# Will this change to a Trainium2 kernel pass its check?

The kernel runs 3 model parts in a row (fnetl, yuan, dsdec) on the 8 cores of one Trainium2 chip. It is written with Tile and Bass and kept as a source tree under src/, which a build step joins into one file. The check builds it, runs it in the instruction-level simulator with the race detector on, and compares the outputs with a reference. The source before the change passes.

## The change

~~~diff
--- a/src/dsdec/loads.py
+++ b/src/dsdec/loads.py
@@ -15,11 +15,9 @@
     return Load(place, kit.arena[place], kit.arena[place][:], kit.ins[name][:, :, :].rearrange("(k p) h e -> p k (h e)", k=KC))
 def first(kit):
     a, ins, out = kit.arena, kit.ins, []
-    for b in (2, 0, 1):
-        out += sequence(kit, b)
-    out += angles(kit) + [latent(kit, "WUK", "dsdec_w_uk"), latent(kit, "WUV", "dsdec_w_uv")]
-    out += layout.load(kit, "WQ3", "dsdec_w_q") + layout.load(kit, "WKV", "dsdec_w_kv")
-    return out + [Load("GCR", a["GCR"], a["GCR"][:, :], ins["dsdec_g_c"][:].unsqueeze(0).to_broadcast([3, 512]))]
+    out += sequence(kit, 2) + sequence(kit, 0) + angles(kit) + [latent(kit, "WUK", "dsdec_w_uk")]
+    out += layout.load(kit, "WQ3", "dsdec_w_q") + layout.load(kit, "WKV", "dsdec_w_kv") + sequence(kit, 1)
+    return out + [latent(kit, "WUV", "dsdec_w_uv"), Load("GCR", a["GCR"], a["GCR"][:, :], ins["dsdec_g_c"][:].unsqueeze(0).to_broadcast([3, 512]))]
 def rest(kit):
     a, ins = kit.arena, kit.ins
     out = layout.paired(layout.load(kit, "WG3", "dsdec_w_gate", 4), layout.load(kit, "WU3", "dsdec_w_up", 4))
--- a/src/fnetl/loads.py
+++ b/src/fnetl/loads.py
@@ -13,6 +13,6 @@
         for place, name in (("CD", "fnetl_cos_d"), ("SD", "fnetl_sin_d")):
             rows = ins[name][:, :].rearrange("(k p) f -> p k f", k=KP)
             out.append(Load(f"{place}{k}", a[place], a[place][:, k : k + 2, :], rows[:, k : k + 2, :]))
-    out += [constants.load_of(kit, "TABF", constants.tables())] + layout.load(kit, "WU1", "fnetl_w_m0up", 2)
+    out += layout.load(kit, "WU1", "fnetl_w_m0up", 2) + [constants.load_of(kit, "TABF", constants.tables())]
     return out + layout.load(kit, "WD1", "fnetl_w_m0down", 2)
 
--- a/src/fnetl/stage_ffn.py
+++ b/src/fnetl/stage_ffn.py
@@ -7,8 +7,7 @@
 GELU, ALU = mybir.ActivationFunctionType.Gelu_apprx_tanh, mybir.AluOpType
 ALL = 8 * HALF
 BIAS_BANK = 7
-EVEN_BANKS, AHEAD = (5, 6, 7, 0, 1, 2, 3, 4), 4
-FIRST_FOLDS = 4
+EVEN_BANKS, AHEAD = (5, 6, 7, 0, 1, 2, 3, 4), 6
 def residual(kit):
     nc, a, dve, pool = kit.nc, kit.arena, kit.dve, kit.pool
     both = a["STAT"][:, 0:KD]
@@ -83,25 +82,26 @@
 def even_up(kit):
     nc, a, pe, act, dve = kit.nc, kit.arena, kit.pe, kit.act, kit.dve
     with kit.section("fnetl_even_up") as s:
-        folds = FoldHalves(kit, ("WK", range(KD)), ("WQ", range(FIRST_FOLDS)))
-        up(kit, EVEN, (4, 5, 6, 7), lambda m: folds.steps(3))
-        kit.stream.feed(until="WV", after=(pe, 3))
+        folds = FoldHalves(kit, ("WK", range(KD)))
+        up(kit, EVEN, (4, 5, 6, 7), lambda m: folds.steps(2))
+        kit.stream.feed(until="WQ", after=(pe, 3))
         nc.scalar.preload_act_table_set(norm.TABLES)
         s.ends_all(pe, act)
         s.last()
         s.ends(pe, *a.get("IN1", "WU1"))
-        s.ends(act, *a.get("H1", "STAT", "WK", "WQ", "FOLD", "YGA"))
-        s.ends(dve, *a.get("YGA", "WK", "WQ", "FOLD"))
-def even_down_ahead(kit):
-    for m in range(0, AHEAD, 2):
+        s.ends(act, *a.get("H1", "STAT", "WK", "FOLD", "YGA"))
+        s.ends(dve, *a.get("YGA", "WK", "FOLD"))
+def even_down_ahead(kit, first, last):
+    for m in range(first, last, 2):
         pair = (m, m + 1)
-        down_products(kit, EVEN, pair, [kit.arena.bank(EVEN_BANKS[n], ALL) for n in pair])
+        kit.pe.tick(down_products(kit, EVEN, pair, [kit.arena.bank(EVEN_BANKS[n], ALL) for n in pair])[-1])
 def even_down(kit):
     a, pe, act, dve = kit.arena, kit.pe, kit.act, kit.dve
     with kit.section("fnetl_even_down") as s:
-        folds = FoldHalves(kit, ("WQ", range(FIRST_FOLDS, KD)))
-        down(kit, s, EVEN, EVEN_BANKS, made=AHEAD, meanwhile=lambda m: folds.steps(1))
-        kit.stream.feed(until="UP1:0", after=(pe, 2))
+        folds = FoldHalves(kit, ("WQ", range(KD)))
+        folds.steps(2)
+        down(kit, s, EVEN, EVEN_BANKS, made=AHEAD, meanwhile=lambda m: folds.steps(2))
+        kit.stream.feed(until="UP0:1", after=(pe, 1))
         s.ends_all(pe, act, dve)
         s.last()
         s.ends(pe, *a.get("H1", "WD1"))
--- a/src/fnetl/stage_norm.py
+++ b/src/fnetl/stage_norm.py
@@ -14,10 +14,10 @@
     with kit.section("fnetl_norm") as s:
         full = summed(kit, s, ODD, "SUM0", (0, 1))
         banks, sums = [[a.bank(bank, 4 * HALF)] for bank in (0, 1)], [a.bank(bank, HALF) for bank in (2, 3)]
-        count, rate = norm.centered(kit, full, banks, sums, vec(kit, "fnetl_g_b0"), tokens=HALF, meanwhile=lambda: stage_ffn.even_down_ahead(kit))
+        count, rate = norm.centered(kit, full, banks, sums, vec(kit, "fnetl_g_b0"), tokens=HALF, meanwhile=lambda: stage_ffn.even_down_ahead(kit, 0, 4))
         act.hold(nc.vector, count)
         dve.chain()
-        enter.run(kit, s, a["CV"][:, :, :HALF], rate, a.bank(4, HALF))
+        enter.run(kit, s, a["CV"][:, :, :HALF], rate, a.bank(4, HALF), lambda: stage_ffn.even_down_ahead(kit, 4, stage_ffn.AHEAD))
         s.last()
         s.ends(pe, *a.get("CB", "IDF", "X1R", "VB", "SQ", "SQ2", "ONES_B", "H1", "WD1"))
         s.ends(act, *a.get("VB", "VS", "CV", "SQ", "LNR", "Y0T", "EPS", "SQ2"))
--- a/src/fnetl/stage_rows.py
+++ b/src/fnetl/stage_rows.py
@@ -8,7 +8,7 @@
 def partial(kit):
     nc, a = kit.nc, kit.arena
     with kit.section("fnetl_dft") as s:
-        kit.stream.feed(until="TABF")
+        kit.stream.feed(until="WU1:0")
         rank = nc.scalar.partition_id()
         rows = kit.ins["fnetl_x"][bass.ds(rank // 2 * (2 * ROWS), 2 * ROWS), :].rearrange("(w p) f -> p w f", w=2)
         kit.stream.aside(nc.scalar, [constants.own_masks(kit, rank * 128), Load("XH", a["XH"], a["XH"][:], rows)], 0)
@@ -24,7 +24,7 @@
 def run(kit):
     nc, a, pe, act, dve, pool = kit.nc, kit.arena, kit.pe, kit.act, kit.dve, kit.pool
     with kit.section("fnetl_rows") as s:
-        kit.stream.feed(until="WU1:1", after=(pool, pool.tick(nc.gpsimd.nop())))
+        kit.stream.feed(until="TABF", after=(pool, pool.tick(nc.gpsimd.nop())))
         banks, full = dft.whole_sums(kit, s, lambda: constants.turn_vectors(kit, 5))
         count, rate = norm.centered(kit, full, banks, [a.bank(4, 80), a.bank(7, 80)], vec(kit, "fnetl_g_a0"), tokens=ROWS)
         act.hold(nc.vector, count)
--- a/src/yuan/enter.py
+++ b/src/yuan/enter.py
@@ -9,7 +9,7 @@
     dve.tick(nc.vector.tensor_tensor(cv, cv, norm.over(rate, KZ), MULT))
     dve.chain()
     return [dve.tick(nc.vector.tensor_tensor(out, cv, norm.along(vec(kit, "fnetl_b_b0"), ROWS), ADD)) for out in outs]
-def run(kit, s, cv, rate, total):
+def run(kit, s, cv, rate, total, meanwhile):
     nc, a, pe, act, dve = kit.nc, kit.arena, kit.pe, kit.act, kit.dve
     squares, z = a["SQ2"][:, 0:KZ, :], part_of(a["Y0T"][:], ODD)
     sent, made = scaled(kit, cv, rate, a["ZR"][:], z)
@@ -17,6 +17,7 @@
     dve.hold(nc.scalar, made)
     act.hold(nc.tensor, act.tick(nc.scalar.activation(squares, z, ACTF.Square)))
     pe.hold(nc.scalar, pe.tick(norm.column_sum(kit, total, squares)))
+    meanwhile()
     norm.inverse_rms(kit, total, ROWS, 1024, place=a["LNZ"])
     s.ends(act, a["LNZ"])
 
--- a/src/yuan/loads.py
+++ b/src/yuan/loads.py
@@ -8,7 +8,7 @@
         for c, name in enumerate(("yuan_cos", "yuan_sin"))
     ]
 def plan(kit):
-    out = layout.load(kit, "WK", "yuan_w_k") + layout.load(kit, "WQ", "yuan_w_q") + angles(kit)
+    out = layout.load(kit, "WK", "yuan_w_k") + angles(kit) + layout.load(kit, "WQ", "yuan_w_q")
     return out + layout.load(kit, "WV", "yuan_w_v") + gate_up(kit, 0)[:2] + layout.load(kit, "WO", "yuan_w_o")
 def gate_up(kit, half):
     gate, up = (layout.load(kit, f"{place}{half}", name, 2, 8 * half) for place, name in (("GATE", "yuan_w_gate"), ("UP", "yuan_w_up")))
--- a/src/yuan/stage_ffn.py
+++ b/src/yuan/stage_ffn.py
@@ -37,6 +37,7 @@
     with kit.section("yuan_ffn") as s:
         made = []
         kit.stream.feed(until="GCR")
+        kit.stream.hold(nc.tensor, "GATE1:0", "UP1:0")
         for m in range(4):
             products(kit, m, 2)
         kit.stream.hold(nc.tensor, "GATE1:1", "UP1:1")
~~~

## Review

The diff rewrites FoldHalves use, AHEAD and the even_down sections in src/fnetl/stage_ffn.py. Which banks, waits and holds do down_products, down and up set in that file, and which engine does each use?

~~~text
$ cat -n src/fnetl/stage_ffn.py | sed -n '1,80p'
1	from concourse import mybir
2	from src.common import constants, evacuate, norm
3	from src.common.constants import vec
4	from src.common.layout import cols
5	from src.fnetl.config import EVEN, HALF, KD, KF, ODD, ROWS, part_of
6	from src.yuan.prepare import FoldHalves
7	GELU, ALU = mybir.ActivationFunctionType.Gelu_apprx_tanh, mybir.AluOpType
8	ALL = 8 * HALF
9	BIAS_BANK = 7
10	EVEN_BANKS, AHEAD = (5, 6, 7, 0, 1, 2, 3, 4), 4
11	FIRST_FOLDS = 4
12	def residual(kit):
13	    nc, a, dve, pool = kit.nc, kit.arena, kit.dve, kit.pool
14	    both = a["STAT"][:, 0:KD]
15	    dve.hold(nc.gpsimd, dve.tick(nc.vector.tensor_tensor(both, vec(kit, "fnetl_b_a0"), vec(kit, "fnetl_b_m0down"), ALU.add)))
16	    for part in (ODD, EVEN):
17	        x, rate = a["X1R"][:, part], part_of(a["LNR"][:, 80 : 80 + ROWS], part)
18	        pool.tick(nc.gpsimd.tensor_tensor(x, part_of(a["CV"][:], part), norm.over(rate, KD), ALU.mult))
19	        pool.chain()
20	        pool.tick(nc.gpsimd.tensor_tensor(x, x, norm.along(both, HALF), ALU.add))
21	def bias_of(kit):
22	    return kit.arena["STAT"][:, KD : KD + KF]
23	def hidden_bias(kit):
24	    nc, a, pe, dve = kit.nc, kit.arena, kit.pe, kit.dve
25	    column, sums = vec(kit, "fnetl_b_a0"), a.bank(BIAS_BANK, KF)
26	    for m in range(KF):
27	        for k in range(KD):
28	            ins = nc.tensor.matmul(sums[:, m : m + 1], a["WU1"][:, k, cols(m)], column[:, k : k + 1], start=k == 0, stop=k == KD - 1)
29	    pe.hold(nc.vector, pe.tick(ins))
30	    return dve.tick(nc.vector.tensor_tensor(bias_of(kit), sums, vec(kit, "fnetl_b_m0up"), ALU.add))
31	def up(kit, part, banks, meanwhile=None):
32	    nc, a, pe, act = kit.nc, kit.arena, kit.pe, kit.act
33	    got, out = a[f"IN{part}"][:].rearrange("p r (k t) -> p r k t", k=KD), a["H1"][:, :, ALL * part : ALL * part + ALL]
34	    filled = []
35	    for m in range(KF):
36	        for k in range(KD):
37	            ins = nc.tensor.matmul(a.bank(banks[m], ALL), a["WU1"][:, k, cols(m)], got[:, :, k, :], start=k == 0, stop=k == KD - 1)
38	            if m == k == 0:
39	                pe.tick(ins)
40	        full = pe.tick(ins)
41	        if meanwhile:
42	            meanwhile(m)
43	        pe.hold(nc.scalar, full)
44	        filled.append(act.tick(nc.scalar.activation(out[:, m, :], a.bank(banks[m], ALL), GELU, bias=bias_of(kit)[:, m : m + 1])))
45	    return filled
46	def down_products(kit, part, blocks, outs, filled=None):
47	    nc, a = kit.nc, kit.arena
48	    hidden = a["H1"][:, :, ALL * part : ALL * part + ALL]
49	    for i, ks in enumerate((range(KF // 2), range(KF // 2, KF))):
50	        done = []
51	        if filled and blocks[0] == 0:
52	            kit.stream.hold(nc.tensor, f"WD1:{i}")
53	        for m, out in zip(blocks, outs):
54	            for k in ks:
55	                if filled and m == 0:
56	                    kit.act.hold(nc.tensor, filled[k])
57	                ins = nc.tensor.matmul(out, a["WD1"][:, k, cols(m)], hidden[:, k, :], start=k == 0, stop=k == KF - 1)
58	            done.append(ins)
59	    return done
60	def down(kit, s, part, banks, filled=None, made=0, meanwhile=None):
61	    def product(blocks, outs):
62	        return down_products(kit, part, blocks, outs, filled)
63	    evacuate.by_receiver(kit, s, KD, banks, product, per_part=KD, tokens=HALF, part=part, made=made, after_pair=meanwhile)
64	def odd(kit):
65	    nc, a, pe, act, dve, pool = kit.nc, kit.arena, kit.pe, kit.act, kit.dve, kit.pool
66	    with kit.section("fnetl_ffn") as s:
67	        residual(kit)
68	        s.ends(pool, a["X1R"])
69	        bias_done = hidden_bias(kit)
70	        constants.cast_tables_rest(kit)
71	        s.ends(dve, *a.get("TABF", "CB"))
72	        nc.scalar.preload_act_table(GELU)
73	        kit.stream.feed(until="CSN", after=(pe, 2))
74	        dve.hold(nc.tensor, bias_done)
75	        filled = up(kit, ODD, (0, 1, 2, 3))
76	        down(kit, s, ODD, (4, 5, 6, 7, 0, 1, 2, 3), filled)
77	        s.ends_all(pe, act, dve)
78	        s.last()
79	        s.ends(pool, *a.get("CV", "STAT", "LNR"))
80	        s.ends(pe, *a.get("IN0", "H1", "WU1", "WD1", "VECB"))
~~~

EVEN_BANKS puts blocks 4 and 5 in banks 1 and 2; down hands made to evacuate.by_receiver; down_products returns the last half's matmuls, and the diff's even_down_ahead now ticks one. How does by_receiver treat blocks below made: which tick does it wait on, and when does it call after_pair?

~~~text
$ cat -n src/common/evacuate.py | sed -n '1,60p'
1	from src.common import fold
2	def by_receiver(kit, s, blocks, banks, product, *, per_part, tokens, part=0, made=0, after_pair=None, after_part=None):
3	    nc, a, pe = kit.nc, kit.arena, kit.pe
4	    left = []
5	    for first in range(0, blocks, 2):
6	        pair, outs = (first, first + 1), []
7	        for m in pair:
8	            if m >= len(banks):
9	                line, count = left[m - len(banks)]
10	                line.hold(nc.tensor, count)
11	            outs.append(a.bank(banks[m % len(banks)], 8 * tokens))
12	        full = [pe.tick(ins) for ins in product(pair, outs)] if first >= made else [0, 0]
13	        for m, out, count in zip(pair, outs, full):
14	            line, engine = (kit.dve, nc.vector) if m % 2 else (kit.act, nc.scalar)
15	            copy = nc.vector.tensor_copy if m % 2 else nc.scalar.copy
16	            if count:
17	                pe.hold(engine, count)
18	            to = fold.part_view(kit, part + m // per_part, per_part)
19	            left.append((line, line.tick(copy(to[:, :, m % per_part, :], out.rearrange("p (s t) -> p s t", s=8)))))
20	        if after_pair:
21	            after_pair(first)
22	        if first % per_part == per_part - 2:
23	            whole = part + first // per_part
24	            s.ends(kit.act, a[f"OUT{whole}"])
25	            s.ends(kit.dve, a[f"OUT{whole}"])
26	            if after_part:
27	                after_part(whole)
~~~

Lines 12-17 of by_receiver give made blocks count 0, so no pe.hold precedes their copies: scalar for block 4, vector for block 5. Hazard one: those copies may outrun the matmuls. Hazard two: banks 1 and 2 may still be read. Which banks do norm and enter get in stage_norm?

~~~text
$ cat -n src/fnetl/stage_norm.py | sed -n '1,40p'
1	from concourse import mybir
2	from src.common import fold, norm
3	from src.common.constants import vec
4	from src.fnetl import stage_ffn
5	from src.fnetl.config import EVEN, HALF, KD, ODD, ROWS, part_of
6	from src.yuan import enter
7	HALVES = (slice(0, 4 * HALF), slice(4 * HALF, 8 * HALF))
8	def summed(kit, s, part, place, banks):
9	    for h, bank in enumerate(banks):
10	        fold.start(kit, bank, kit.arena["X1R"][:, part, 4 * h : 4 * h + 4, :].rearrange("p m t -> p (m t)"))
11	    return [fold.receive(kit, s, place, bank, cols=HALVES[h], last=h == 1) for h, bank in enumerate(banks)]
12	def run(kit):
13	    nc, a, pe, act, dve = kit.nc, kit.arena, kit.pe, kit.act, kit.dve
14	    with kit.section("fnetl_norm") as s:
15	        full = summed(kit, s, ODD, "SUM0", (0, 1))
16	        banks, sums = [[a.bank(bank, 4 * HALF)] for bank in (0, 1)], [a.bank(bank, HALF) for bank in (2, 3)]
17	        count, rate = norm.centered(kit, full, banks, sums, vec(kit, "fnetl_g_b0"), tokens=HALF, meanwhile=lambda: stage_ffn.even_down_ahead(kit))
18	        act.hold(nc.vector, count)
19	        dve.chain()
20	        enter.run(kit, s, a["CV"][:, :, :HALF], rate, a.bank(4, HALF))
21	        s.last()
22	        s.ends(pe, *a.get("CB", "IDF", "X1R", "VB", "SQ", "SQ2", "ONES_B", "H1", "WD1"))
23	        s.ends(act, *a.get("VB", "VS", "CV", "SQ", "LNR", "Y0T", "EPS", "SQ2"))
24	        s.ends(dve, *a.get("VB", "VS", "CV", "LNR", "Y0T", "VECB"))
25	        s.ends_all(pe, act, dve)
26	def even(kit):
27	    nc, a, pe, act, dve = kit.nc, kit.arena, kit.pe, kit.act, kit.dve
28	    with kit.section("fnetl_norm_even") as s:
29	        full = summed(kit, s, EVEN, "SUME", (4, 5))
30	        banks, sums = [[a.bank(bank, 4 * HALF)] for bank in (4, 5)], [a.bank(bank, HALF) for bank in (6, 7)]
31	        norm.centered(kit, full, banks, sums, vec(kit, "fnetl_g_b0"), tokens=HALF, places=("VBE", "VSE", "CVE", "SQE"), rates=a["LNZ"])
32	        s.last()
33	        s.ends(pe, *a.get("CB", "IDF", "X1R", "VBE", "SQE", "ONES_B"))
34	        s.ends(act, *a.get("VBE", "VSE", "CVE", "SQE", "LNZ", "EPS"))
35	        s.ends(dve, *a.get("VBE", "VSE", "CVE", "VECB"))
36	        s.ends_all(pe, act, dve)
37	def even_scaled(kit):
38	    a, dve = kit.arena, kit.dve
39	    with kit.section("fnetl_even_scaled") as s:
40	        enter.scaled(kit, a["CVE"][:], a["LNZ"][:, HALF : 2 * HALF], part_of(a["Y0T"][:], EVEN))
~~~

The same by_receiver lines leave the order of made blocks to code outside evacuate.py, and the diff runs the new products inside enter.run. Where does src/yuan/enter.py tick the tensor engine, which engines hold on it, and which lines of other engines follow?

~~~text
$ cat -n src/yuan/enter.py | sed -n '1,40p'
1	from concourse import mybir
2	from src.common import norm
3	from src.common.constants import vec
4	from src.fnetl.config import ODD, part_of
5	from src.yuan.config import KZ, ROWS
6	ACTF, ADD, MULT = mybir.ActivationFunctionType, mybir.AluOpType.add, mybir.AluOpType.mult
7	def scaled(kit, cv, rate, *outs):
8	    nc, dve = kit.nc, kit.dve
9	    dve.tick(nc.vector.tensor_tensor(cv, cv, norm.over(rate, KZ), MULT))
10	    dve.chain()
11	    return [dve.tick(nc.vector.tensor_tensor(out, cv, norm.along(vec(kit, "fnetl_b_b0"), ROWS), ADD)) for out in outs]
12	def run(kit, s, cv, rate, total):
13	    nc, a, pe, act, dve = kit.nc, kit.arena, kit.pe, kit.act, kit.dve
14	    squares, z = a["SQ2"][:, 0:KZ, :], part_of(a["Y0T"][:], ODD)
15	    sent, made = scaled(kit, cv, rate, a["ZR"][:], z)
16	    s.at(dve.sem, sent, [a["ZR"]])
17	    dve.hold(nc.scalar, made)
18	    act.hold(nc.tensor, act.tick(nc.scalar.activation(squares, z, ACTF.Square)))
19	    pe.hold(nc.scalar, pe.tick(norm.column_sum(kit, total, squares)))
20	    norm.inverse_rms(kit, total, ROWS, 1024, place=a["LNZ"])
21	    s.ends(act, a["LNZ"])
~~~

In stage_norm.centered gets banks 0 and 1 and sums 2 and 3; enter.run puts the column sum in bank 4, and nothing read after the new meanwhile line holds on its tick. Blocks 4 and 5 fill banks 1 and 2. Where do norm's centered, column_sum, inverse_rms and FoldHalves, hold and feed lie?

~~~text
$ grep -rnE 'def (centered|column_sum|inverse_rms|hold|feed|aside|section|ends_all|last|chain|steps|tick|even_down|even_scaled|even_up|at|ends|bank|load|paired|join)\(|class |even_down|even_up|FoldHalves|even_scaled|stage_norm\.' src
src/schedule.py:46:        stage_ffn.even_up(kit)
src/schedule.py:48:        stage_norm.run(kit)
src/schedule.py:50:        stage_ffn.even_down(kit)
src/schedule.py:57:        stage_norm.even(kit)
src/schedule.py:60:        stage_norm.even_scaled(kit)
src/schedule.py:61:        stage_norm.rows(kit, 3)
src/common/norm.py:8:def column_sum(kit, total, src, *, first=True, last=True):
src/common/norm.py:13:def inverse_rms(kit, total, tokens, width, rows=128, place=None):
src/common/norm.py:20:def centered(kit, full, banks, sums, gain, *, tokens, width=1024, places=("VB", "VS", "CV", "SQ"), rates=None, meanwhile=None):
src/common/section.py:1:class Section:
src/common/section.py:13:    def ends(self, line, *tensors):
src/common/section.py:15:    def ends_all(self, *lines):
src/common/section.py:18:    def at(self, sem, value, tensors):
src/common/section.py:20:    def last(self):
src/common/kit.py:6:class Kit:
src/common/kit.py:18:    def section(self, name):
src/common/arena.py:5:class Arena:
src/common/arena.py:30:    def bank(self, i, cols, *, rows=128, at=0, dtype=mybir.dt.float32):
src/common/lines.py:1:class Line:
src/common/lines.py:6:    def tick(self, instruction):
src/common/lines.py:10:    def hold(self, engine, count=None):
src/common/lines.py:12:    def chain(self):
src/common/stream.py:7:class Stream:
src/common/stream.py:22:    def feed(self, size=None, *, until=None, after=None):
src/common/stream.py:31:    def aside(self, engine, loads, lane):
src/common/stream.py:54:    def hold(self, engine, *keys):
src/common/layout.py:4:def load(kit, place, name, pieces=1, first=0):
src/common/layout.py:13:def paired(first, second):
src/common/exchange.py:7:class Part(NamedTuple):
src/common/exchange.py:28:class Exchange:
src/build.py:43:class Module:
src/build.py:112:            self.edit(n.lineno, line.index(n.name.encode(), line.index(b"class " if isinstance(n, ast.ClassDef) else b"def ", n.col_offset) + 4), n.name, self.prefix + n.name)
src/build.py:158:def load(name):
src/fnetl/stage_ffn.py:6:from src.yuan.prepare import FoldHalves
src/fnetl/stage_ffn.py:83:def even_up(kit):
src/fnetl/stage_ffn.py:85:    with kit.section("fnetl_even_up") as s:
src/fnetl/stage_ffn.py:86:        folds = FoldHalves(kit, ("WK", range(KD)), ("WQ", range(FIRST_FOLDS)))
src/fnetl/stage_ffn.py:95:def even_down_ahead(kit):
src/fnetl/stage_ffn.py:99:def even_down(kit):
src/fnetl/stage_ffn.py:101:    with kit.section("fnetl_even_down") as s:
(51 lines in all)
~~~

The grep put centered at src/common/norm.py:20, inverse_rms at line 13, and even_down at schedule.py:50 after stage_norm.run. Which engine last reads banks 1 and 2 in centered, and does a hold after inverse_rms's column sum or a later vector instruction cover blocks 4 and 5?

~~~text
$ cat -n src/common/norm.py | sed -n '1,60p'
1	from concourse import mybir
2	ACTF, ALU = mybir.ActivationFunctionType, mybir.AluOpType
3	TABLES = "natural_log_exp_and_others"
4	def over(ap, blocks):
5	    return ap.unsqueeze(1).to_broadcast([ap.shape[0], blocks, ap.shape[1]])
6	def along(ap, tokens):
7	    return ap.unsqueeze(2).to_broadcast([ap.shape[0], ap.shape[1], tokens])
8	def column_sum(kit, total, src, *, first=True, last=True):
9	    blocks = src.shape[1]
10	    for m in range(blocks):
11	        ins = kit.nc.tensor.matmul(total, kit.arena["ONES_B"][:], src[:, m, :], start=first and m == 0, stop=last and m == blocks - 1)
12	    return ins
13	def inverse_rms(kit, total, tokens, width, rows=128, place=None):
14	    nc, act, lnr = kit.nc, kit.act, place or kit.arena["LNR"]
15	    second = lnr.shape[1] // 2
16	    log, rate = lnr[:rows, :tokens], lnr[:rows, second : second + tokens]
17	    act.tick(nc.scalar.activation(log, total, ACTF.Ln, bias=kit.arena["EPS"][:rows], scale=1.0 / width))
18	    act.chain()
19	    return act.tick(nc.scalar.activation(rate, log, ACTF.Exp, scale=-0.5)), rate
20	def centered(kit, full, banks, sums, gain, *, tokens, width=1024, places=("VB", "VS", "CV", "SQ"), rates=None, meanwhile=None):
21	    nc, a, pe, act, dve = kit.nc, kit.arena, kit.pe, kit.act, kit.dve
22	    vb, vs, cv, sq = a.get(*places)
23	    half = lambda t, h: t[:, 4 * h : 4 * h + 4, :tokens]
24	    def out(line, copy, to, h):
25	        step = 4 // len(banks[h])
26	        for i, bank in enumerate(banks[h]):
27	            at = 4 * h + step * i
28	            ins = copy(to[:, at : at + step, :tokens], bank.rearrange("p (m t) -> p m t", m=step))
29	        return line.tick(ins)
30	    pe.hold(nc.scalar, full[0])
31	    low = out(act, nc.scalar.copy, vb, 0)
32	    moved = out(act, nc.scalar.copy, vs, 0)
33	    pe.hold(nc.vector, full[1])
34	    high = out(dve, nc.vector.tensor_copy, vb, 1)
35	    out(dve, nc.vector.tensor_copy, vs, 1)
36	    act.hold(nc.tensor, low)
37	    column_sum(kit, sums[0], half(vb, 0), last=False)
38	    dve.hold(nc.tensor, high)
39	    pe.hold(nc.vector, pe.tick(column_sum(kit, sums[0], half(vb, 1), first=False)))
40	    act.hold(nc.vector, moved)
41	    dve.chain()
42	    for h in range(2):
43	        minus = nc.vector.scalar_tensor_tensor(half(cv, h), over(sums[0], 4), -1.0 / width, half(vs, h), ALU.mult, ALU.add)
44	        dve.hold(nc.scalar, dve.tick(minus))
45	        act.hold(nc.tensor, act.tick(nc.scalar.activation(half(sq, h), half(cv, h), ACTF.Square)))
46	        ins = column_sum(kit, sums[1], half(sq, h), first=h == 0, last=h == 1)
47	    pe.hold(nc.scalar, pe.tick(ins))
48	    if meanwhile:
49	        meanwhile()
50	    for h in range(2):
51	        act.hold(nc.vector, act.n - 1 + h)
52	        dve.tick(nc.vector.tensor_tensor(half(cv, h), half(cv, h), along(gain[:, 4 * h : 4 * h + 4], tokens), ALU.mult))
53	    return inverse_rms(kit, sums[1], tokens, width, place=rates)
~~~

Hazard two closes: norm.py lines 30-47 put the readers of banks 1 and 2 before the Square that enter.py line 18 makes the tensor engine wait for. Hazard one stays: inverse_rms holds nothing new. Which stage stands at schedule.py line 49, between the new matmuls and their copies in even_down?

~~~text
$ cat -n src/schedule.py | sed -n '20,85p'
20	def run(tc, ins, outs):
21	    kit = Kit(tc, ins, outs)
22	    kit.stream.plan(
23	        fnetl_loads.plan(kit), yuan_loads.plan(kit), yuan_loads.gate_up(kit, 0)[2:], yuan_loads.gate_up(kit, 1),
24	        yuan_loads.down(kit), dsdec_loads.first(kit), dsdec_loads.rest(kit),
25	    )
26	    fnetl(kit)
27	    yuan(kit)
28	    dsdec(kit)
29	    assert not kit.stream.pending, kit.stream.pending[0].key
30	def halves(kit, name):
31	    return (gather(flat(kit.arena[f"{name}{part}"]), kit.arena[f"IN{part}"][:]) for part in range(2))
32	def scatter_parts(kit):
33	    return (scatter(kit.arena[f"OUT{part}"][:], kit.arena[f"SUM{part}"][:]) for part in range(2))
34	def store(kit, engine, out, rows):
35	    for _ in kit.exchange.on_root([engine.engine]):
36	        engine.dma_start(out, rows)
37	def fnetl(kit):
38	    a, exchange = kit.arena, kit.exchange
39	    stage_rows.partial(kit)
40	    exchange.send(to_partner(lambda rank: a["PS"][:, 1 - rank % 2], a["PX"][:]))
41	    stage_rows.run(kit)
42	    exchange.send(*halves(kit, "X1B"))
43	    stage_ffn.odd(kit)
44	    with exchange.over(*a.get("SUM0", "GZ", "RATEZ", "SUME")):
45	        exchange.send(scatter(a["OUT0"][:], a["SUM0"][:]))
46	        stage_ffn.even_up(kit)
47	        prepare.turn_angles(kit, (2, 3))
48	        stage_norm.run(kit)
49	        exchange.send(gather(flat(a["ZR"]), a["GZ"][:]), gather(a["LNZ"][:, 40:80], a["RATEZ"][:]))
50	        stage_ffn.even_down(kit)
51	        exchange.send(scatter(a["OUT1"][:], a["SUME"][:]))
52	def yuan(kit):
53	    a, exchange, send = kit.arena, kit.exchange, kit.exchange.send
54	    with exchange.over(*a.get("SUM0", "SUM1", "IN0", "IN1", "RATE")):
55	        stage_attention.run(kit)
56	        send(*scatter_parts(kit))
57	        stage_norm.even(kit)
58	        yuan_norm.run(kit)
59	        exchange.start(*halves(kit, "H2T"), gather(a["LNR"][:, 80:120], a["RATE"][:]))
60	        stage_norm.even_scaled(kit)
61	        stage_norm.rows(kit, 3)
62	        exchange.arrive(1, block=True)
63	        yuan_ffn.first(kit)
64	        exchange.arrive()
65	    send(to_root(a["Y0R"][:80, :], a["Y0G"][:], lambda r: a["Y0G"][:, r, :]))
66	    store(kit, kit.nc.gpsimd, kit.outs[0][:, :].rearrange("(r p) f -> p r f", r=8), a["Y0G"][:])
67	    yuan_ffn.run(kit)
68	    last_rows = [gather(flat(a[f"P24{part}"]), a[f"GX{part}"][:]) for part in range(2)]
69	    rows = [scatter(a[f"OUT{part}"][:], a[f"IN{part}"][:]) for part in range(2)]
70	    send(*(x for pair in zip(last_rows, rows) for x in pair))
71	def dsdec(kit):
72	    nc, a, send = kit.nc, kit.arena, kit.exchange.send
73	    stage_cache.run(kit)
74	    stage_queries.first(kit)
75	    stage_queries.run(kit)
76	    send(scatter_tokens(a["QS"][:], a["GQ"][:]))
77	    stage_attend.run(kit)
78	    kit.tc.no_sync_barrier()
79	    send(*(scatter_rows(a["CTX"][32 * b : 32 * b + 16, :], a["GC"][8 * b : 8 * b + 8]) for b in range(3)))
80	    stage_out.run(kit)
81	    rows = to_root(a["Y1R"][:], a["Y1G"][:], lambda r: a["Y1G"][:, r, :])
82	    sums = [to_root(flat(a[f"FS{h}"]), a[f"FR{h}"][:], lambda r, h=h: a[f"FR{h}"][:, r, :], own=False) for h in range(2)]
83	    products = [gather(flat(a[f"OS{h}"]), a[f"GO{h}"][:]) for h in range(2)]
84	    with kit.exchange.over(*a.get("GO0", "GO1", "Y1G"), *(part.dst for part in sums)):
85	        kit.exchange.start(*products)
~~~

Line 49 of schedule.py is an exchange of ZR and LNZ; those lines do not show whether scalar or vector wait there for the tensor engine. Each stage runs in kit.section, and the earlier grep put Section in section.py. Does opening or ending a section make scalar and vector wait for the last tensor tick?

~~~text
$ cat -n src/common/section.py | sed -n '1,60p'
1	class Section:
2	    def __init__(self, kit, name):
3	        self.kit, self.done = kit, {}
4	        self.guard = kit.tc.tile_critical(name=name, done=self.done)
5	    def __enter__(self):
6	        for line in self.kit.lines:
7	            line.n = 0
8	        self.kit.arena.touched.clear()
9	        self.kit.arena.used.clear()
10	        self.kit.stream.enter(self)
11	        self.guard.__enter__()
12	        return self
13	    def ends(self, line, *tensors):
14	        self.at(line.sem, line.n, tensors)
15	    def ends_all(self, *lines):
16	        for line in lines:
17	            self.ends(line, *(self.kit.arena.banks[i] for i in sorted(self.kit.arena.touched)))
18	    def at(self, sem, value, tensors):
19	        self.done.setdefault((sem, value), []).extend(t[:] for t in tensors)
20	    def last(self):
21	        for line in self.kit.lines:
22	            if line.n:
23	                line.chain()
24	                line.tick(line.engine.nop())
25	                self.at(line.sem, line.n, ())
26	    def __exit__(self, *exc):
27	        self.kit.stream.close()
28	        listed = {t.name for tensors in self.done.values() for t in tensors}
29	        missing = {name for name in self.kit.arena.used if self.kit.arena.placed[name].name not in listed}
30	        assert exc[0] or not missing, f"done= leaves out {sorted(missing)}: the section would drain"
31	        for line in self.kit.lines:
32	            assert exc[0] or not line.n or (line.sem, line.n) in self.done, "last() is missing"
33	        return self.guard.__exit__(*exc)
~~~

Section.last adds a chained nop per line that has ticked, and stage_norm lines 21 to 25 end banks at that count, after the new products. Hazard three: the diff reorders loads and adds a hold on GATE1:0. How does src/common/stream.py, named by the grep, order feed, hold and close?

~~~text
$ cat -n src/common/stream.py | sed -n '1,75p'
1	from collections import namedtuple
2	RING = 7
3	Load = namedtuple("Load", "key target dst src")
4	Ticket = namedtuple("Ticket", "section sem value")
5	def kilobytes(load):
6	    return load.dst.free_nbytes() / 1024
7	class Stream:
8	    def __init__(self, tc):
9	        self.nc = tc.nc
10	        self.sems = [tc.alloc_semaphore(f"stream_{i}") for i in range(RING)]
11	        self.counts = [0] * RING
12	        self.turn = 0
13	        self.section = None
14	        self.group = []
15	        self.pending, self.tickets = [], {}
16	        self.sides = [tc.alloc_semaphore(f"stream_side{i}") for i in range(2)]
17	    def enter(self, section):
18	        self.section, self.counts = section, [0] * RING
19	    def plan(self, *lists):
20	        for loads in lists:
21	            self.pending += loads
22	    def feed(self, size=None, *, until=None, after=None):
23	        if after:
24	            after[0].hold(self.nc.sync, after[1])
25	        if until:
26	            size = sum(map(kilobytes, self.pending[: 1 + max(i for i, x in enumerate(self.pending) if x.key == until)]))
27	        while self.pending and size >= kilobytes(self.pending[0]) - 0.01:
28	            load = self.pending.pop(0)
29	            size -= kilobytes(load)
30	            self.start(load)
31	    def aside(self, engine, loads, lane):
32	        for load in loads:
33	            engine.dma_start(load.dst, load.src).then_inc(self.sides[lane], 16)
34	        for load in loads:
35	            self.section.at(self.sides[lane], 16 * len(loads), (load.target,))
36	            self.tickets[load.key] = [Ticket(self.section, self.sides[lane], 16 * len(loads))]
37	    def start(self, load):
38	        engine = self.nc.sync
39	        if self.group and self.group[-1].key != load.key:
40	            self.close()
41	        i = self.turn % RING
42	        if not self.group and self.counts[i]:
43	            engine.wait_ge(self.sems[i], self.counts[i])
44	        engine.dma_start(load.dst, load.src).then_inc(self.sems[i], 16)
45	        self.counts[i] += 16
46	        self.group.append(load)
47	    def close(self):
48	        if self.group:
49	            i = self.turn % RING
50	            self.section.at(self.sems[i], self.counts[i], {id(load.target): load.target for load in self.group}.values())
51	            self.tickets.setdefault(self.group[0].key, []).append(Ticket(self.section, self.sems[i], self.counts[i]))
52	            self.group = []
53	            self.turn += 1
54	    def hold(self, engine, *keys):
55	        self.close()
56	        for ticket in (t for key in keys for t in self.tickets[key]):
57	            if ticket.section is self.section:
58	                engine.wait_ge(ticket.sem, ticket.value)
~~~

In stream.py lines 54-58 hold waits just for loads started in the same section, and line 26 fails on an until key already gone. Hazards left: TABF and WUV read without a hold. Which feeds and holds stand in src, and who reads TABF?

~~~text
$ grep -rnE 'stream\.(feed|hold)|"TABF"|"GATE1|GATE\{|"WUV"' src
src/common/constants.py:52:    kit.stream.hold(nc.vector, "MASKS")
src/common/constants.py:60:    kit.stream.hold(nc.tensor, "VECR")
src/common/constants.py:67:    kit.dve.tick(kit.nc.vector.tensor_copy(kit.arena["CB"][:, 128:WIDTH], kit.arena["TABF"][:]))
src/common/plan.py:50:    "TABF": ("C", 8768, (128, 316), f32),
src/common/plan.py:79:    "GATE1": ("A", 22016, (128, 8, 688), bf),
src/common/plan.py:130:    "WUV": ("H", 2048, (128, 4, 256), bf),
src/fnetl/stage_rows.py:11:        kit.stream.feed(until="TABF")
src/fnetl/stage_rows.py:27:        kit.stream.feed(until="WU1:1", after=(pool, pool.tick(nc.gpsimd.nop())))
src/fnetl/stage_ffn.py:52:            kit.stream.hold(nc.tensor, f"WD1:{i}")
src/fnetl/stage_ffn.py:71:        s.ends(dve, *a.get("TABF", "CB"))
src/fnetl/stage_ffn.py:73:        kit.stream.feed(until="CSN", after=(pe, 2))
src/fnetl/stage_ffn.py:88:        kit.stream.feed(until="WV", after=(pe, 3))
src/fnetl/stage_ffn.py:104:        kit.stream.feed(until="UP1:0", after=(pe, 2))
src/fnetl/dft.py:12:    kit.stream.hold(nc.tensor, "CT")
src/fnetl/dft.py:27:    nc, a, pe, act, dve, hold = kit.nc, kit.arena, kit.pe, kit.act, kit.dve, kit.stream.hold
src/fnetl/loads.py:16:    out += [constants.load_of(kit, "TABF", constants.tables())] + layout.load(kit, "WU1", "fnetl_w_m0up", 2)
src/dsdec/stage_out.py:20:                w = a["WUV"][:, k, 128 * head : 128 * head + 128]
src/dsdec/stage_out.py:35:        s.ends(pe, *a.get("CB", "GC", "GCT", "WUV", "WO3", "MX3"))
src/dsdec/stage_cache.py:22:            kit.stream.feed(**fed, after=(pe, pe.n))
src/dsdec/stage_attend.py:96:        kit.stream.feed(until="WD3", after=(kit.pool, kit.pool.tick(nc.gpsimd.nop())))
src/dsdec/loads.py:20:    out += angles(kit) + [latent(kit, "WUK", "dsdec_w_uk"), latent(kit, "WUV", "dsdec_w_uv")]
src/yuan/stage_ffn.py:39:        kit.stream.feed(until="GCR")
src/yuan/stage_ffn.py:42:        kit.stream.hold(nc.tensor, "GATE1:1", "UP1:1")
src/yuan/stage_ffn.py:61:        s.ends(pe, *a.get("IN0", "IN1", "GATE0", "UP0", "GATE1", "UP1"))
src/yuan/stage_ffn.py:62:        kit.stream.feed(until="WU3:0", after=(pe, full))
src/yuan/stage_ffn.py:83:        kit.stream.hold(nc.tensor, "WDN")
src/yuan/prepare.py:14:                kit.stream.hold(nc.scalar, place)
~~~

The one TABF read printed is constants.py 67, and GATE1:0 has no feed between even_down's and yuan/stage_ffn.py 39; CSN, WQ and UP0:1 remain pending at their feeds. Where does WU1, whose first piece now loads in fnetl_dft, lie beside that stage's tiles?

~~~text
$ grep -rnE '"(WU1|WD1|XH|PS|PX|CD|SD|CT|TABF|MASKS|VECR|VECB|CB|VB|VS|CV|X1R|H1|WK|WQ|WV|FOLD|GATE0|UP1)": \(|def products|products\(kit, m|islice|next\(|StopIteration|def steps|class FoldHalves|cast_tables_rest|def first\(kit' src
src/common/constants.py:66:def cast_tables_rest(kit):
src/common/plan.py:24:    "CB": ("K", 0, (128, 444), bf),
src/common/plan.py:27:    "VECB": ("K", 2048, (128, 108), bf),
src/common/plan.py:39:    "MASKS": ("K", 7488, (128, 3), f32),
src/common/plan.py:41:    "CD": ("A", 5120, (128, 4, 1024), bf),
src/common/plan.py:42:    "SD": ("A", 13312, (128, 4, 1024), bf),
src/common/plan.py:43:    "CT": ("A", 21504, (80, 2, 2, 640), bf),
src/common/plan.py:44:    "X1R": ("C", 0, (128, 2, 8, 40), f32),
src/common/plan.py:47:    "XH": ("A", 32384, (80, 2, 512), bf),
src/common/plan.py:48:    "PS": ("A", 34432, (128, 2, 8, 80), bf),
src/common/plan.py:49:    "PX": ("W8", 0, (128, 8, 80), bf),
src/common/plan.py:50:    "TABF": ("C", 8768, (128, 316), f32),
src/common/plan.py:51:    "VECR": ("C", 10816, (128, 128), bf),
src/common/plan.py:54:    "H1": ("C", 12800, (128, 4, 640), bf),
src/common/plan.py:55:    "WU1": ("D", 0, (128, 8, 512), bf),
src/common/plan.py:56:    "WD1": ("D", 8192, (128, 4, 1024), bf),
src/common/plan.py:57:    "FOLD": ("H", 0, (128, 4, 256), bf),
src/common/plan.py:58:    "VS": ("W1", 0, (128, 8, 80), f32),
src/common/plan.py:59:    "CV": ("W2", 0, (128, 8, 80), f32),
src/common/plan.py:63:    "VB": ("W7", 0, (128, 8, 80), bf),
src/common/plan.py:77:    "GATE0": ("A", 0, (128, 8, 688), bf),
src/common/plan.py:80:    "UP1": ("A", 33024, (128, 8, 688), bf),
src/common/plan.py:81:    "WQ": ("B", 0, (128, 16, 256), bf),
src/common/plan.py:82:    "WK": ("B", 8192, (128, 16, 256), bf),
src/common/plan.py:83:    "WV": ("B", 16384, (128, 16, 256), bf),
src/fnetl/stage_ffn.py:70:        constants.cast_tables_rest(kit)
src/dsdec/loads.py:16:def first(kit):
src/dsdec/stage_queries.py:25:    def products(self, part, *js):
src/dsdec/stage_queries.py:51:def first(kit):
src/yuan/stage_ffn.py:12:def products(kit, m, *quarters):
src/yuan/stage_ffn.py:24:def first(kit):
src/yuan/stage_ffn.py:29:            ins = products(kit, m, 0, 1)
src/yuan/stage_ffn.py:41:            products(kit, m, 2)
src/yuan/stage_ffn.py:46:                products(kit, m, 0, 1, 2)
src/yuan/stage_ffn.py:47:            full = pe.tick(products(kit, m, 3))
src/yuan/prepare.py:5:class FoldHalves:
src/yuan/prepare.py:8:    def steps(self, count):
~~~

WU1 is at D 0, while the printed DFT tiles are at A, K, C and W8; the one other D tile printed is WD1, at D 8192. The grep did not show FoldHalves.steps' body. Which GATE and UP piece does each quarter of products read?

~~~text
$ grep -rnE 'self\b|quarter|range\(count|while |pop\(|count\)|f"(GATE|UP)|FOLD|"(GATE|UP|GCR)|def gate_up|range\(4\)|section\("yuan_ffn|place, |min\(' src/yuan
src/yuan/config.py:7:FT = [(128 * m, min(128, HID - 128 * m)) for m in range(6)]
src/yuan/project.py:9:    def __init__(self, kit, s):
src/yuan/project.py:10:        self.kit, a = kit, kit.arena
src/yuan/project.py:11:        self.z = a["GZ"][:].rearrange("p r (k t) -> p r k t", k=KZ)
src/yuan/project.py:12:        self.full, self.products, self.turns, self.turned, self.values_full, self.values_out = [], [], [], [], [], []
src/yuan/project.py:14:        self.by_block = kit.dve.tick(kit.nc.vector.tensor_copy(by_block, self.z.rearrange("p r k t -> p k r t")))
src/yuan/project.py:16:        self.rate = a["RATEZ"][:].rearrange("p r t -> p (r t)")
src/yuan/project.py:17:        self.column = a["STAT"][:, 56:59]
src/yuan/project.py:18:    def raw(self, j):
src/yuan/project.py:20:        out = self.kit.arena.bank(RAW[j], T)
src/yuan/project.py:22:            w = self.kit.arena[name][:, k, 128 * head : 128 * head + 128]
src/yuan/project.py:23:            ins = self.kit.nc.tensor.matmul(out, w, self.z[:, :, k, :], start=k == 0, stop=k == KZ - 1)
src/yuan/project.py:24:        self.full.append(self.kit.pe.tick(ins))
src/yuan/project.py:25:    def scale_tables(self):
src/yuan/project.py:26:        for c, table in enumerate(self.kit.arena.get("COS2", "SIN2")):
src/yuan/project.py:27:            ins = self.kit.nc.vector.tensor_tensor(self.kit.arena["CRS"][:, c, :], table[:], self.rate, MULT)
src/yuan/project.py:28:        self.kit.dve.tick(ins)
src/yuan/project.py:29:        self.kit.dve.chain()
src/yuan/project.py:30:    def product(self, j):
src/yuan/project.py:31:        kit, nc, a = self.kit, self.kit.nc, self.kit.arena
src/yuan/project.py:32:        kit.pe.hold(nc.vector, self.full[j])
src/yuan/project.py:35:        self.products.append(kit.dve.tick(ins))
src/yuan/project.py:36:    def rates(self, bank):
src/yuan/project.py:37:        kit, nc = self.kit, self.kit.nc
src/yuan/project.py:39:        for i, (first, count) in enumerate(TT):
src/yuan/project.py:40:            ins = nc.tensor.matmul(out[:count, i : i + 1], self.rate[:1, first : first + count], kit.arena["IDF"][:1, :1], start=True, stop=True)
src/yuan/project.py:42:        nc.scalar.copy(self.column[:120, 0:2], out[:120, 0:2])
src/yuan/project.py:43:        self.rates_out = kit.act.tick(nc.scalar.copy(self.column[:80, 2:3], out[:80, 2:3]))
src/yuan/project.py:44:    def turn(self, j):
src/yuan/project.py:45:        kit, nc, a = self.kit, self.kit.nc, self.kit.arena
src/yuan/project.py:47:            line, count = self.turned[j - 2]
src/yuan/project.py:48:            line.hold(nc.tensor, count)
src/yuan/project.py:49:        kit.dve.hold(nc.tensor, self.products[j])
src/yuan/project.py:53:        self.turns.append(kit.pe.tick(ins))
src/yuan/project.py:54:    def turn_leaves(self, j, line):
src/yuan/project.py:55:        kit, nc = self.kit, self.kit.nc
src/yuan/project.py:57:        kit.pe.hold(line.engine, self.turns[j])
src/yuan/project.py:59:        self.turned.append((line, line.tick(scaled(kit.arena["QK"][:, j, :], out, scale))))
src/yuan/project.py:60:    def values(self, i):
src/yuan/project.py:61:        kit, (first, count), (bank, at) = self.kit, TT[i], VALUES[i]
(123 lines in all)
~~~

The printed lines stop in project.py, so the body of FoldHalves.steps and the quarter-to-piece mapping stay unread. Printed lines close the bank hazard; the copy hazard rests on tile_critical, which was not read, and doubts are left on loads and folds. Does the changed kernel pass the check?

## Verdict

1. The change makes blocks 4 and 5 of the even down product in enter.run, makes all WQ folds in even_down, and starts GATE1:0 and UP1:0 later.
2. Banks: EVEN_BANKS puts these blocks in banks 1 and 2. Their readers in norm.py 30-47 precede the Square that enter.py 18 makes the tensor engine await, before the new products. The column sum keeps bank 4. Closed.
3. Copies (heaviest risk): by_receiver lines 12-17 give made blocks count 0, so scalar and vector copy them without a hold. Before, line 17 held for both. Now Section.last chains the tensor line, adds a nop, and stage_norm 21-25 end H1, WD1 and the touched banks at that count; even_down is a new section. It likely waits there; tile_critical itself was not read.
4. GATE1:0 and UP1:0: the grep shows no feed after even_down's until stage_ffn.py 39. Stream.hold waits for loads of its own section, and the new hold precedes products(kit, m, 2); line 29 uses quarters 0 and 1. That quarter 2 is piece GATE1:0 is likely, not read.
5. TABF now loads in fnetl_rows; its printed read, constants.py 67, is called in the later section fnetl_ffn. WQ loads in even_up and is folded in even_down.
6. Open: FoldHalves.steps past its eighth block (2 + 4 * 2 = 10), other tiles at D 0 during fnetl_dft, and the dsdec load order. Each likely holds, so the change passes.

Forecast: passes.

## The check

~~~text
tile_stack_fnetl_yuan_dsdec.py: 39 modules, 2052 lines
Relative error of output 0 in the simulator: 3.311e-03
Relative error of output 1 in the simulator: 6.543e-03
Relative error of output 2 in the simulator: 7.509e-03
1 passed
~~~

## What the pass rests on

The changed kernel passed, with three output errors below 1e-2; the run does not show why. The quarter mapping was left open, and the new hold in yuan/stage_ffn.py is a wait the diff adds. Which tiles does quarter 2 read at lines 12-50, and does anything else there wait for GATE1:0?

~~~text
$ cat -n src/yuan/stage_ffn.py | sed -n '1,66p'
1	from concourse import mybir
2	from src.common import evacuate, norm
3	from src.common.layout import cols
4	from src.yuan.config import FT, KD, LATE, ROWS, T
5	SILU, MULT = mybir.ActivationFunctionType.Silu, mybir.AluOpType.mult
6	BANKS = ((0, 1), (2, 3), (4, 5), (6, 7))
7	SHORT = FT[-1][1]
8	def outputs(kit, m):
9	    count, up_from = FT[m][1], 64 if FT[m][1] <= 64 else 0
10	    gate, up = (kit.arena.bank(bank, T) for bank in BANKS[m % 4])
11	    return gate[:count, :], up[up_from : up_from + count, :]
12	def products(kit, m, *quarters):
13	    a, (first, count), per = kit.arena, FT[m], KD // 4
14	    for quarter in quarters:
15	        half, at = quarter // 2, per * (quarter % 2)
16	        got = a[f"IN{half}"][:].rearrange("p r (k t) -> p r k t", k=KD // 2)
17	        for k in range(at, at + per):
18	            for out, name in zip(outputs(kit, m), ("GATE", "UP")):
19	                ins = kit.nc.tensor.matmul(
20	                    out, a[f"{name}{half}"][:, k, first : first + count], got[:, :, k, :],
21	                    start=quarter == 0 and k == 0, stop=quarter == 3 and k == at + per - 1,
22	                )
23	    return ins
24	def first(kit):
25	    pe = kit.pe
26	    with kit.section("yuan_ffn_first") as s:
27	        kit.pool.hold(kit.nc.sync, kit.pool.tick(kit.nc.gpsimd.nop()))
28	        for m in range(4):
29	            ins = products(kit, m, 0, 1)
30	        pe.hold(kit.nc.gpsimd, pe.tick(ins))
31	        kit.pool.tick(kit.nc.gpsimd.nop())
32	        s.last()
33	        s.ends(pe, *kit.arena.get("IN0", "GATE0", "UP0"))
34	        s.ends_all(pe)
35	def run(kit):
36	    nc, a, pe, act, dve = kit.nc, kit.arena, kit.pe, kit.act, kit.dve
37	    with kit.section("yuan_ffn") as s:
38	        made = []
39	        kit.stream.feed(until="GCR")
40	        kit.stream.hold(nc.tensor, "GATE1:0", "UP1:0")
41	        for m in range(4):
42	            products(kit, m, 2)
43	        kit.stream.hold(nc.tensor, "GATE1:1", "UP1:1")
44	        for m, (_, count) in enumerate(FT):
45	            if m >= 4:
46	                dve.hold(nc.tensor, made[m - 4])
47	                products(kit, m, 0, 1, 2)
48	            full = pe.tick(products(kit, m, 3))
49	            (gate, up), scaled, gated = outputs(kit, m), a["GT"][:count, m % 2], a["SG"][:count, m % 2, :]
50	            pe.hold(nc.vector, full)
51	            rate = a["RATE"][:count].rearrange("p r t -> p (r t)")
52	            over = dve.tick(nc.vector.tensor_tensor(scaled[:, 0, :], gate, rate, MULT))
53	            dve.tick(nc.vector.tensor_tensor(scaled[:, 1, :], up, rate, MULT))
54	            dve.hold(nc.scalar, over)
55	            act.hold(nc.vector, act.tick(nc.scalar.activation(gated, scaled[:, 0, :], SILU)))
56	            dve.chain()
57	            if m == len(FT) - 1:
58	                nc.vector.tensor_tensor(a["HID"][64 : 64 + count, m, :], gated, scaled[:, 1, :], MULT)
59	            made.append(dve.tick(nc.vector.tensor_tensor(a["HID"][:count, m, :], gated, scaled[:, 1, :], MULT)))
60	        s.ends(act, a["GT"])
61	        s.ends(dve, *a.get("GT", "RATE"))
62	        s.ends(pe, *a.get("IN0", "IN1", "GATE0", "UP0", "GATE1", "UP1"))
63	        kit.stream.feed(until="WU3:0", after=(pe, full))
64	        nc.scalar.preload_act_table_set(norm.TABLES)
65	        def product(blocks, outs):
66	            for m, out in zip(blocks, outs):
~~~

Quarter 2 reads GATE1 and UP1, k 0 to 3, at line 42; lines 35-42 show no other wait for GATE1:0 and UP1:0. Removing line 40 could end as a race or as a read of unwritten bytes. Where in lib/concourse do the two messages arise?

~~~text
$ grep -rnE 'potentially conflicting|uninitialized|RaceCondition' lib/concourse
(library or docs, not printed)
~~~

The grep pointed to timeline_sim.py, bass_interp.py and the race_detector stubs: a race exception class and a separate unwritten-read check exist, and which comes first was not shown. Line 40 alone was seen to hold the tensor engine for GATE1:0 and UP1:0. Does the kernel fail without it, and by which check?

The stream.hold on GATE1:0 and UP1:0 in yuan/stage_ffn.py line 40 makes the tensor engine wait for the two loads that line 39 starts in the same section. Line 42 then multiplies by k blocks 0 to 3 of GATE1 and UP1. Without the hold, no printed line between 39 and 42 orders the matmuls after the DMA writes, and the hold at line 43 comes after the reads. The matmuls should read bytes that are not yet loaded, so the run should stop on a data race or on a read of unwritten memory.

~~~diff
--- a/src/yuan/stage_ffn.py
+++ b/src/yuan/stage_ffn.py
@@ -37,7 +37,6 @@
     with kit.section("yuan_ffn") as s:
         made = []
         kit.stream.feed(until="GCR")
-        kit.stream.hold(nc.tensor, "GATE1:0", "UP1:0")
         for m in range(4):
             products(kit, m, 2)
         kit.stream.hold(nc.tensor, "GATE1:1", "UP1:1")
~~~

The build should succeed and the run should fail at the quarter 2 matmuls of yuan_ffn: likely the check of read bytes reports GATE1 or UP1 as uninitialized or conflicting; otherwise the race detector should raise RaceCondition on the same tiles.

~~~text
tile_stack_fnetl_yuan_dsdec.py: 39 modules, 2051 lines
E   concourse.bass_interp.WorkerRaceCondition: Worker process crashed during simulation: 2 (exit code 1), 4 (exit code 1), 5 (exit code 1), 7 (exit code 1)
E   Worker 2 raised bass_rust.RaceCondition: Single-core race (core 1)
E   READ(timed_kernel/GATE1_108) without proper synchronization with prior op WRITE(timed_kernel/GATE1_108) that updates stream_1 to 64, but this READ only waited on stream_1 >= 48. The prior op is SDMA packets on HWDGE queue of SP (qSPDynamicHW) engines 0,1,2,3,4,5,6,7,8,9,10,11,12,13,14,15 (#24 on engine 0).
E   Prior Instruction I-2014 :  SP DMACopy wait:S[stream_1]>=48 out=[dt.bfloat16@timed_kernel/GATE1_108_set:[[5504, 128], [688, 4], [1, 688]]] in=[dt.bfloat16@yuan_w_gate_set+704512:[[688, 128], [88064, 4], [1, 688]]] queue=qSPDynamicHW mode=Copy oob_is_err=True cce_op=AluOpType.bypass single_packet=False ant_dge_precooked=True  update:S[stream_1]+=16 layer=timed_kernel
E   Current Instruction I-2053 :  PE Matmult wait:S[DMAHOSTGEN2_88]>=64 out=[dt.float32@bank0_set:[[512, 128], [1, 320]]] in=[dt.bfloat16@timed_kernel/IN1_708_set:[[2560, 128], [320, 8], [1, 40]], dt.bfloat16@timed_kernel/GATE1_108_set:[[5504, 128], [1, 128]]] start_tensor_calc=False stop_tensor_calc=False tile_size=(128, 128) tile_position=(0, 0)  layer=timed_kernel
E   Prior WRITE AP: PhysicalAccessPattern(ap=[[5504, 128], [688, 4], [1, 688]], offset=0, dtype=dt.bfloat16, dynamic_ap_info=None, memref='timed_kernel/GATE1_108', memsetref='timed_kernel/GATE1_108_set', shape_register=None, bass_ap=None)
E   Current READ AP: PhysicalAccessPattern(ap=[[5504, 128], [1, 128]], offset=0, dtype=dt.bfloat16, dynamic_ap_info=None, memref='timed_kernel/GATE1_108', memsetref='timed_kernel/GATE1_108_set', shape_register=None, bass_ap=None)
E   Shadow view of prior WRITE:952
E   Shadow view of current READ:1008
E   Prior Instruction Traceback:
E     File "test_sim_stack_fnetl_yuan_dsdec.py", line 1161, in test_tile_stack_fnetl_yuan_dsdec
E       _rtest()
E     File "test_sim_stack_fnetl_yuan_dsdec.py", line 867, in test_tile_stack_fnetl_yuan_dsdec
E       _ret = tile_stack_fnetl_yuan_dsdec_kernel(tc, ins, outs)
E     File "src/main.py:5, in tile_stack_fnetl_yuan_dsdec_kernel
E       schedule__run(tc, ins, outs)
E     File "src/schedule.py:27, in schedule__run
E       schedule__yuan(kit)
E     File "src/schedule.py:67, in schedule__yuan
E       yuan_stage_ffn__run(kit)
E     File "src/yuan/stage_ffn.py:39, in yuan_stage_ffn__run
E       kit.stream.feed(until="GCR")
E     File "src/common/stream.py:30, in feed
E       self.start(load)
E     File "src/common/stream.py:44, in start
E       engine.dma_start(load.dst, load.src).then_inc(self.sems[i], 16)
E   Current Instruction Traceback:
E     File "test_sim_stack_fnetl_yuan_dsdec.py", line 1161, in test_tile_stack_fnetl_yuan_dsdec
E       _rtest()
E     File "test_sim_stack_fnetl_yuan_dsdec.py", line 867, in test_tile_stack_fnetl_yuan_dsdec
E       _ret = tile_stack_fnetl_yuan_dsdec_kernel(tc, ins, outs)
E     File "src/main.py:5, in tile_stack_fnetl_yuan_dsdec_kernel
E       schedule__run(tc, ins, outs)
E     File "src/schedule.py:27, in schedule__run
E       schedule__yuan(kit)
E     File "src/schedule.py:67, in schedule__yuan
E       yuan_stage_ffn__run(kit)
E     File "src/yuan/stage_ffn.py:41, in yuan_stage_ffn__run
E       yuan_stage_ffn__products(kit, m, 2)
E     File "src/yuan/stage_ffn.py:19, in yuan_stage_ffn__products
E       ins = kit.nc.tensor.matmul(
E   caused by RuntimeError: in instruction I-2053: OpDebugInfo(OpDebugInfoData { op_name: None, tensorizer_id: None, filename: Some("tile_stack_fnetl_yuan_dsdec.py"), lineno: Some(1842), bass_funcname: Some("yuan_stage_ffn__products"), kernel_name: Some("test_tile_stack_fnetl_yuan_dsdec:timed_kernel"), 
E   (The other workers' errors are in this exception's `raised`, and on stderr.)
1 failed
~~~

## Why

The diff ends the feed of even_down at UP0:1, so GATE1:0 and UP1:0 start at the feed in src/yuan/stage_ffn.py line 39, in the section whose quarter 2 matmuls read GATE1 and UP1 at line 42. The stream.hold at line 40 stands between feed and matmuls, and that version passed. With only this hold removed, worker 2 raised RaceCondition: the GATE1 write started at line 39 brings stream_1 to 64, while the matmul read had waited only for stream_1 >= 48. This isolates the hold for GATE1; UP1, the copies of blocks 4 and 5, the folds and the reordered loads were not isolated.

In these runs, quarter 2 matmuls on a GATE1 piece fed in their own section passed with a stream.hold between feed and matmul, and raced without it.

Read before the verdict: src/fnetl/stage_ffn.py:1-80, src/common/evacuate.py:1-60, src/fnetl/stage_norm.py:1-40, src/yuan/enter.py:1-40, src/common/norm.py:1-60, src/schedule.py:20-85, src/common/section.py:1-60, src/common/stream.py:1-75.
